# Will this change to a Trainium2 kernel pass its check?

The kernel runs 3 model parts in a row (sana, mpt1b, qwenmoe) on the 8 cores of one Trainium2 chip. It is written with Tile and Bass and kept as a source tree under src/, which a build step joins into one file. The check builds it, runs it in the instruction-level simulator with the race detector on, and compares the outputs with a reference. The source before the change passes.

## The change

~~~diff
--- a/src/common/stream.py
+++ b/src/common/stream.py
@@ -8,6 +8,7 @@
 class Stream:
     def __init__(self, kn):
         self.kn, self.tc, self.nc, self.turn = kn, kn.tc, kn.nc, 0
+        self.waiting = []
         self.ring = [kn.tc.alloc_semaphore(f"stream{i}") for i in range(RING)]
     def load(self, pieces, queue=None):
         queue = queue or self.nc.sync
@@ -21,8 +22,15 @@
                 for sem, (_, loads) in zip(sems, group):
                     for dst, src in loads:
                         queue.dma_start(out=dst, in_=src, **cut(src)).then_inc(sem, 16)
-    def hold(self, event):
-        hold(self.kn, self.nc.sync, event, "loads keep clear of the exchange")
+    def hold(self, *event):
+        hold(self.kn, self.nc.sync, self.kn[("event", *event)], "loads keep clear of the exchange")
+    def later(self, pieces):
+        self.waiting += pieces
+    def drip(self, *event, count=1):
+        now, self.waiting = self.waiting[:count], self.waiting[count:]
+        if now:
+            self.hold(*event)
+            self.load(now)
 class Weights:
     def __init__(self, kn, name, cuts, columns):
         self.cuts, self.tiles = list(zip(cuts, cuts[1:])), []
--- a/src/mpt1b/qkv.py
+++ b/src/mpt1b/qkv.py
@@ -5,12 +5,17 @@
 def prepare(kn):
     kn.keep("m_v", [P, SLOTS, COLS], BF16)
     kn.keep("m_kt", [P, HEADS, SLOTS * P], BF16)
-def project(kn, s):
+def begin(kn, s):
     accs = [kn.psum("acc", [P, COLS], F32) for _ in range(3)]
-    r = kn["m_rstd", ("x3", s)][:]
-    weights = [[kn[f"mpt1b_{n}"][k] for k in range(KT)] for n in "qkv"]
-    kn.kept["event", "m_qkv", s] = accumulate(kn, [kn["g1"][:, s, k, :] for k in range(KT)], [(a[:], w) for a, w in zip(accs, weights)])
-    qk = kn.tile("m_qk", [P, 2 * COLS], BF16)
+    multiply(kn, s, accs, range(KT // 2))
+    return accs
+def multiply(kn, s, accs, ks):
+    weights = [[kn[f"mpt1b_{n}"][k] for k in ks] for n in "qkv"]
+    outs = [(a[:], w) for a, w in zip(accs, weights)]
+    return accumulate(kn, [kn["g1"][:, s, k, :] for k in ks], outs, first=ks[0] == 0, last=ks[-1] == KT - 1)
+def finish(kn, s, accs):
+    kn.kept["event", "m_qkv", s] = multiply(kn, s, accs, range(KT // 2, KT))
+    r, qk = kn["m_rstd", ("x3", s)][:], kn.tile("m_qk", [P, 2 * COLS], BF16)
     kn.nc.vector.tensor_scalar(out=qk[:, 0:COLS], in0=accs[0][:], scalar1=r, scalar2=SCALE, op0=ALU.mult, op1=ALU.mult)
     kn.evac.scale(qk[:, COLS:], accs[1][:], r, "act")
     kn.evac.scale(kn["m_v"][:, s, :], accs[2][:], r, "act")
--- a/src/sana/down.py
+++ b/src/sana/down.py
@@ -6,7 +6,7 @@
     kn.keep("x3", [P, 4, COLS], BF16)
     kn.nc.gpsimd.memset(kn["g0"][96:P, :, HID_KT - 1, :], 1.0)
 def down(kn, s):
-    acc = project(kn, kn["g0"], kn["sana_wdown"], s, [HID_P] * (HID_KT - 1) + [HID_P + 1])
+    acc = project(kn, "down", kn["g0"], kn["sana_wdown"], s, [HID_P] * (HID_KT - 1) + [HID_P + 1])
     x3 = kn["x3"][:, s, :]
     kn.nc.vector.tensor_tensor(out=x3, in0=kn["res"][:, s, :], in1=acc[:], op=ALU.add)
     if s < 3:
--- a/src/sana/ln1.py
+++ b/src/sana/ln1.py
@@ -26,13 +26,13 @@
     return xn
 def turn(kn, chunk, slots, xs, engines):
     nc, vec, dst = kn.nc, kn["ln1_vec"], kn["g1"]
-    ps = kn.psum("tp", [P, len(chunk), 2, P], BF16)
+    ps = kn.psum("tp", [P, len(chunk), len(slots), P], BF16)
     for k in chunk:
         n = min(P, D - k * P)
         for j, xn in enumerate(xs):
             nc.tensor.transpose(out=ps[0:n, k - chunk[0], j, :], in_=xn[:, k * P : k * P + n], identity=kn.const.ident[:])
     for i, k in enumerate(chunk):
         n = min(P, D - k * P)
-        at = dst[0:n, slots[0] : slots[0] + 2, k, :]
+        at = dst[0:n, slots[0] : slots[-1] + 1, k, :]
         kn.evac.affine(at, ps[0:n, i, :, :], vec[0:n, k : k + 1], vec[0:n, KT + k : KT + k + 1], engines[i % len(engines)])
 
--- a/src/sana/loads.py
+++ b/src/sana/loads.py
@@ -1,7 +1,7 @@
 from src.common import split
-from src.common.base import CORES, P
+from src.common.base import P
 from src.common.stream import Weights
-from src.sana.config import COLS, D, FIRST, HID_KT, HID_P, HW, KT, RUNS, TWICE, head_cols
+from src.sana.config import COLS, D, FIRST, HID_KT, HID_P, HW, KT, RUNS, head_cols
 PARTS = ((slice(0, split.MAIN), split.main_cols), (slice(split.MAIN, COLS), split.tail_cols))
 def heads(kn, names, cuts):
     cols, out = head_cols(kn.pid), []
@@ -31,21 +31,12 @@
             if j == HID_KT:
                 yield t[HID_P : HID_P + 1, j - i - 1, at], b[cols].unsqueeze(0)
     return Weights(kn, "sana_wdown", cuts, COLS).pieces(loads)
-def output(kn):
+def output(kn, cuts=(0, 8, KT)):
     w = kn.ins["sana_w_o"]
-    weights = Weights(kn, "sana_wo", (0, 16, KT), COLS)
-    body, end = weights.tiles
-    for r in TWICE:
-        kn.nc.gpsimd.memset(end[16 * r : 16 * r + 16, :, :], 0.0)
     def loads(i, j, t):
         for at, of in PARTS:
-            cols = of(kn.pid)
-            for a, b in RUNS if j < KT else ():
-                src = w[FIRST[a] : FIRST[a] + HW * (b - a), cols].rearrange("(r i) n -> i r n", i=HW)
-                for c in range(2):
-                    yield t[:, 2 * a + c : 2 * b : 2, at], src[c * P : (c + 1) * P]
-            for r in range(CORES) if j == KT else ():
-                if r not in TWICE:
-                    yield t[16 * r : 16 * r + 16, :, at], w[FIRST[r] + 256 : FIRST[r] + HW, cols].rearrange("(p a) n -> p a n", a=2)
-    return weights.pieces(loads)
+            for a, b in RUNS:
+                src = w[FIRST[a] : FIRST[a] + HW * (b - a), of(kn.pid)].rearrange("(p k) n -> p k n", k=KT)
+                yield t[16 * a : 16 * b, :, at], src[:, i:j, :]
+    return Weights(kn, "sana_wo", cuts, COLS).pieces(loads)
 
--- a/src/sana/mix.py
+++ b/src/sana/mix.py
@@ -1,6 +1,8 @@
-from src.common.base import ALU, F32, P
+import concourse.bass as bass
+from src.common.base import ALU, CORES, F32, P
 from src.common.columns import send, turn
-from src.sana.config import DEN_EPS, E, HEADS, HW
+from src.common.stream import piece
+from src.sana.config import DEN_EPS, E, HEADS, HW, TWICE
 def mix(kn, s, qt):
     nc = kn.nc
     ps = kn.psum("aux", [P, HW + 16], F32)
@@ -12,11 +14,19 @@
     inv = kn.tile("den", [P, HEADS], F32)
     nc.vector.tensor_scalar(out=inv[:], in0=den, scalar1=DEN_EPS, scalar2=None, op0=ALU.add)
     nc.vector.reciprocal(out=inv[:], in_=inv[:])
+    nc.vector.tensor_tensor(out=inv[:, HEADS - 1 :], in0=inv[:, HEADS - 1 :], in1=kn["keep_last"][:], op=ALU.mult)
     out = kn["rows"].next()
     num = ps[:, 0:HW].rearrange("p (h e) -> p h e", e=E)
     by = inv[:].unsqueeze(2).to_broadcast([P, HEADS, E])
     nc.vector.tensor_tensor(out=out[:, 0:HW].rearrange("p (h e) -> p h e", e=E), in0=num, in1=by, op=ALU.mult)
     return out
 def send_mix(kn, s, rows):
-    send(kn, ("mix", s), kn["g0"][:, s], turn(kn, rows, "cols", 3, "act"), tail=E)
+    send(kn, ("mix", s), kn["g0"][:, s], turn(kn, rows[:, 0:HW], "cols", 3, "act", ways=3), spread=16)
+def prepare(kn):
+    nc, by_core = kn.nc, kn.tile("by_core", [P, CORES], F32)
+    nc.gpsimd.memset(by_core[:], 1.0)
+    for r in TWICE:
+        nc.gpsimd.memset(by_core[:, r : r + 1], 0.0)
+    keep = kn.keep("keep_last", [P, 1], F32)
+    kn.stream.load([piece(keep, (keep[:], by_core[:, bass.ds(kn.pid, 1)]))])
 
--- a/src/sana/oproj.py
+++ b/src/sana/oproj.py
@@ -14,7 +14,7 @@
     res = kn.keep("res", [P, 4, COLS], F32)
     kn.nc.gpsimd.tensor_tensor(out=res[:], in0=kn["x_own"][:], in1=kn["b_o"][:].unsqueeze(1).to_broadcast([P, 4, COLS]), op=ALU.add)
 def project_out(kn, s):
-    acc = project(kn, kn["g0"], kn["sana_wo"], s, [P] * KT)
+    acc = project(kn, "o", kn["g0"], kn["sana_wo"], s, [P] * KT)
     x2 = kn["res"][:, s, :]
     kn.nc.vector.tensor_tensor(out=x2, in0=x2, in1=acc[:], op=ALU.add)
     norm.send_stats(kn, ("x2", s), x2)
--- a/src/sana/plan.py
+++ b/src/sana/plan.py
@@ -7,6 +7,6 @@
     "sana_qt": ("b", 5120, 2), "state": ("b", 6656, 1), "key_sum": ("b", 7424, 1), "den": ("b", 7456, 2), "scaled": ("b", 7520, 1),
     "xn": ("c", 0, 2), "res": ("c", 0, 1), "x3": ("c", 4480, 1),
     "rows0": ("c", 6720, 1), "rows1": ("c", 7488, 1), "rows2": ("c", 8256, 1), "rows3": ("c", 9024, 1), "rows4": ("c", 9792, 1),
-    "sana_g_m": ("d", 0, 1), "sana_b_m": ("d", 576, 1), "x_own": ("kt", 0, 1), "b_o": ("kt", 2240, 1),
+    "by_core": ("b", 8640, 1), "keep_last": ("b", 8672, 1), "sana_g_m": ("d", 0, 1), "sana_b_m": ("d", 576, 1), "x_own": ("kt", 0, 1), "b_o": ("kt", 2240, 1),
 }
 
--- a/src/sana/project.py
+++ b/src/sana/project.py
@@ -1,8 +1,8 @@
 from src.common.base import F32, P
 from src.common.matmul import accumulate
 from src.sana.config import COLS
-def project(kn, buf, w, s, rows):
+def project(kn, name, buf, w, s, rows):
     acc = kn.psum("acc", [P, COLS], F32)
-    accumulate(kn, [buf[0:n, s, k, :] for k, n in enumerate(rows)], [(acc[:], [w[k][0:n] for k, n in enumerate(rows)])])
+    kn.kept["event", name, s] = accumulate(kn, [buf[0:n, s, k, :] for k, n in enumerate(rows)], [(acc[:], [w[k][0:n] for k, n in enumerate(rows)])])
     return acc
 
--- a/src/sana/qkv.py
+++ b/src/sana/qkv.py
@@ -15,12 +15,12 @@
     return [kn["g1"][0 : k_rows(k), s, k, :] for k in ks]
 def weights(kn, name, ks):
     return [kn[f"sana_w{name}"][k][0 : k_rows(k)] for k in ks]
-def keys_values(kn, slots, xs, engines, between=()):
+def keys_values(kn, slots, turns, between=()):
     accs = [[kn.psum("acc", [P, HW], F32) for _ in range(2)] for _ in slots]
-    ln1.turn(kn, ln1.CHUNKS[0], slots, xs, ("act", "dve"))
     for i, ks in enumerate(ln1.CHUNKS):
-        if i + 1 < len(ln1.CHUNKS):
-            ln1.turn(kn, ln1.CHUNKS[i + 1], slots, xs, engines)
+        for c in (0, 1) if i == 0 else (i + 1,):
+            for one, xs, engines in turns if c < len(ln1.CHUNKS) else ():
+                ln1.turn(kn, ln1.CHUNKS[c], one, xs, engines)
         for s, (pk, pv) in zip(slots, accs):
             outs = [(pk[:], weights(kn, "k", ks)), (pv[:], weights(kn, "v", ks))]
             accumulate(kn, operands(kn, s, ks), outs, first=i == 0, last=ks[-1] == KT - 1)
@@ -31,7 +31,7 @@
         kn.evac.copy(kn["sana_v"][:, s, :], pv[:], "dve")
 def queries(kn, s):
     pq, ks = kn.psum("acc", [P, HW], F32), range(KT)
-    accumulate(kn, operands(kn, s, ks), [(pq[:], weights(kn, "q", ks))])
+    kn.kept["event", "q", s] = accumulate(kn, operands(kn, s, ks), [(pq[:], weights(kn, "q", ks))])
     q = kn["rows"].next()
     kn.evac.relu(q[:, 0:HW], pq[:], "act")
     return q
--- a/src/sana/up.py
+++ b/src/sana/up.py
@@ -22,7 +22,7 @@
 def send_normal(kn, s, h):
     send(kn, ("h2", s), kn["g1"][:, s], turn(kn, h, "cols", 3, "act", ways=2), tail=TAIL, spread=16)
 def up(kn, s):
-    acc = project(kn, kn["g1"], kn["sana_wup"], s, [P] * 16 + [96, 97])
+    acc = project(kn, "up", kn["g1"], kn["sana_wup"], s, [P] * 16 + [96, 97])
     h = kn["rows"].next()
     kn.nc.scalar.activation(out=h[:, 0:COLS], in_=acc[:], func=ACTF.Gelu_apprx_tanh)
     return h
--- a/src/schedule.py
+++ b/src/schedule.py
@@ -13,26 +13,29 @@
 from src.sana import down, ln1, loads, mix, oproj, qkv, state, up
 def head(kn):
     load = kn.stream.load
-    load([ln1.load(kn, 0), ln1.vector_loads(kn), ln1.load(kn, 1), ln1.load(kn, 2), ln1.load(kn, 3)], kn.nc.scalar)
+    load([ln1.load(kn, 0), ln1.vector_loads(kn), ln1.load(kn, 1)], kn.nc.scalar)
     load(loads.heads(kn, "kv", (0, 4, 8, 12, 17)))
+    load([ln1.load(kn, 2), ln1.load(kn, 3)])
     load(loads.heads(kn, "q", (0, 8, 17)))
     xs = [ln1.normal(kn, s) for s in range(2)]
     vectors.turn(kn, "ln1_vec", kn["vec_rows"])
     for prepare in (ln1.bias_rows, qkv.prepare):
         prepare(kn)
     later = []
-    qkv.keys_values(kn, (0, 1), xs, ("act",), [lambda: later.append(ln1.normal(kn, 2)), lambda: later.append(ln1.normal(kn, 3))])
+    between = [lambda: later.append(ln1.normal(kn, 2)), lambda: later.append(ln1.normal(kn, 3))]
+    qkv.keys_values(kn, (0, 1), [((0,), xs[:1], ("act", "dve")), ((1,), xs[1:], ("act",))], between)
     load(oproj.residual_loads(kn))
     load(loads.output(kn))
     load(up.vector_loads(kn))
     load(loads.up(kn))
-    for prepare in (state.prepare, down.prepare, keys.prepare, attend.prepare, kn.const.attention):
+    load(loads.down(kn))
+    for prepare in (state.prepare, mix.prepare, down.prepare, keys.prepare, attend.prepare, kn.const.attention):
         prepare(kn)
-    load(loads.down(kn))
     load(norms.gain_loads(kn) + attend.slope_loads(kn))
-    load(mpt_loads.qkv(kn))
-    qkv.keys_values(kn, (2, 3), later, ("act", "dve"))
+    qkv.keys_values(kn, (2, 3), [((2, 3), later, ("act", "dve"))])
 def sana(kn):
+    drip = kn.stream.drip
+    kn.stream.later(mpt_loads.qkv(kn))
     qs, mixes = {}, {}
     qkv.prepare_rows(kn)
     oproj.residual(kn)
@@ -47,55 +50,59 @@
     mix.send_mix(kn, 2, mixes[2])
     mixes[3] = mix.mix(kn, 3, qkv.turn_queries(kn, qs[3]))
     mix.send_mix(kn, 3, mixes[3])
-    oproj.project_out(kn, 0)
-    oproj.project_out(kn, 1)
-    oproj.project_out(kn, 2)
+    for s in range(3):
+        oproj.project_out(kn, s)
+    drip("o", 1)
     up.send_normal(kn, 0, up.second_norm(kn, 0))
     oproj.project_out(kn, 3)
-    up.send_normal(kn, 1, up.second_norm(kn, 1))
-    up.send_normal(kn, 2, up.second_norm(kn, 2))
-    up.send_normal(kn, 3, up.second_norm(kn, 3))
+    drip("o", 3)
+    for s in range(1, 4):
+        up.send_normal(kn, s, up.second_norm(kn, s))
     hs = {0: up.up(kn, 0)}
     for s in range(1, 4):
         hs[s] = up.up(kn, s)
         up.send_hidden(kn, s - 1, hs[s - 1])
+    drip("up", 1)
     up.send_hidden(kn, 3, hs[3])
-    down.down(kn, 0)
-    down.down(kn, 1)
-    down.down(kn, 2)
+    drip("up", 3)
+    for s in range(3):
+        down.down(kn, s)
+    drip("down", 1)
     norms.send_normal(kn, "h1", 0, norms.first(kn, 0))
     down.down(kn, 3)
+    drip("down", 3)
     norms.send_normal(kn, "h1", 1, norms.first(kn, 1))
     norms.send_normal(kn, "h1", 2, norms.first(kn, 2))
 def mpt1b(kn):
     mpt_qkv.prepare(kn)
     mpt_oproj.prepare(kn)
-    qk, ps = {}, {}
-    qk[0] = mpt_qkv.project(kn, 0)
+    accs, ps = {0: mpt_qkv.begin(kn, 0)}, {}
+    qk = {0: mpt_qkv.finish(kn, 0, accs[0])}
     attend.slope_rows(kn)
-    kn.stream.hold(kn["event", "m_qkv", 0])
+    kn.stream.hold("m_qkv", 0)
     kn.stream.load(mpt_loads.output(kn))
     kn.stream.load(mpt_loads.up(kn))
     for s in range(3):
         if s < 2:
-            qk[s + 1] = mpt_qkv.project(kn, s + 1)
+            accs[s + 1] = mpt_qkv.begin(kn, s + 1)
         mpt_qkv.turn_qk(kn, s, qk[s])
         ps[s] = [attend.scores(kn, s, h) for h in range(2)]
-        if s:
-            attend.send_mix(kn, s - 1, ps[s - 1])
+        if s < 2:
+            qk[s + 1] = mpt_qkv.finish(kn, s + 1, accs[s + 1])
+            attend.send_mix(kn, s, ps[s])
+    mpt_oproj.project(kn, 0)
     attend.send_mix(kn, 2, ps[2])
-    for s in range(3):
+    kn.stream.later(mpt_loads.down(kn))
+    kn.stream.drip("m_o", 0, count=2)
+    for s in range(1, 3):
         mpt_oproj.project(kn, s)
+    kn.stream.drip("m_o", 2, count=2)
     for s in range(3):
         norms.send_normal(kn, "m_h2", s, norms.second(kn, s))
     hs = {0: mpt_mlp.up(kn, 0)}
-    kn.stream.hold(kn["event", "m_up", 0])
-    kn.stream.load(mpt_loads.down(kn))
+    kn.stream.drip("m_up", 0, count=4)
     kn.stream.load(keys.load(kn, i) for i in range(4))
     hs[1] = mpt_mlp.up(kn, 1)
-    for s in range(4):
-        down.send_rows(kn, s)
-        down.store(kn, s)
     mpt_mlp.turn_hidden(kn, 0, hs[0])
     mpt_mlp.down(kn, 0)
     for i, engine in enumerate(("act", "dve", "act", "dve")):
@@ -103,9 +110,12 @@
     kn.stream.load(keys.load(kn, i) for i in range(4, 8))
     kn.stream.load(q_loads.small(kn))
     kn.stream.load(q_loads.qkv(kn))
-    kn.stream.load(q_loads.values(kn))
     mpt_mlp.turn_hidden(kn, 1, hs[1])
     mpt_mlp.down(kn, 1)
+    for s in range(4):
+        down.send_rows(kn, s)
+        down.store(kn, s)
+    kn.stream.load(q_loads.values(kn))
     out.reduce(kn, 0)
     q_norm.send_normal(kn)
     hs[2] = mpt_mlp.up(kn, 2)
~~~

## Review

The change moves weight loads, splits the mpt1b projection, re-lays the sana output weight and adds a by_core tile read through a dynamic DMA. Which files make up src, so that memory placement, streams and sends can be located?

~~~text
$ wc -l src/*
    1 src/NAME
  206 src/build.py
   22 src/common/arena.py
   14 src/common/base.py
   23 src/common/columns.py
   39 src/common/consts.py
   26 src/common/evac.py
   27 src/common/exchange.py
   17 src/common/kernel.py
    6 src/common/matmul.py
   17 src/common/norm.py
    4 src/common/order.py
   16 src/common/rows.py
    9 src/common/softmax.py
   10 src/common/split.py
   37 src/common/stream.py
   11 src/common/transpose.py
   16 src/common/vectors.py
   29 src/main.py
   28 src/memory.py
   40 src/mpt1b/attend.py
    8 src/mpt1b/config.py
   18 src/mpt1b/loads.py
   32 src/mpt1b/mlp.py
   20 src/mpt1b/norms.py
   13 src/mpt1b/oproj.py
   17 src/mpt1b/out.py
   10 src/mpt1b/plan.py
   22 src/mpt1b/qkv.py
   47 src/qwenmoe/attend.py
   10 src/qwenmoe/config.py
   18 src/qwenmoe/keys.py
   22 src/qwenmoe/loads.py
   20 src/qwenmoe/norm.py
   24 src/qwenmoe/oproj.py
    6 src/qwenmoe/plan.py
   29 src/qwenmoe/qkv.py
   22 src/qwenmoe/scratch.py
   15 src/sana/config.py
   20 src/sana/down.py
   37 src/sana/ln1.py
   50 src/sana/loads.py
   21 src/sana/mix.py
   20 src/sana/oproj.py
   11 src/sana/plan.py
    7 src/sana/project.py
   39 src/sana/qkv.py
   23 src/sana/state.py
   30 src/sana/up.py
  140 src/schedule.py
 1349 total
~~~

The listing showed src/sana/plan.py with 11 lines, which the change extends by by_core and keep_last. Which offsets and copy counts do the sana tiles hold in regions a, b, c, d and kt?

~~~text
$ cat -n src/sana/plan.py | sed -n '1,11p'
1	W = 280 * 18 * 2
2	QKV = 288 * 18 * 2
3	PLACES = {
4	    "sana_wk": ("r1", 0, 1), "sana_wv": ("r1", QKV, 1), "sana_wq": ("r1", 2 * QKV, 1),
5	    "sana_wo": ("r2", 0, 1), "sana_wup": ("r2", W, 1), "sana_wdown": ("r2", 2 * W, 1),
6	    "sana_k": ("b", 0, 1), "sana_v": ("b", 2304, 1), "cols": ("b", 0, 5),
7	    "sana_qt": ("b", 5120, 2), "state": ("b", 6656, 1), "key_sum": ("b", 7424, 1), "den": ("b", 7456, 2), "scaled": ("b", 7520, 1),
8	    "xn": ("c", 0, 2), "res": ("c", 0, 1), "x3": ("c", 4480, 1),
9	    "rows0": ("c", 6720, 1), "rows1": ("c", 7488, 1), "rows2": ("c", 8256, 1), "rows3": ("c", 9024, 1), "rows4": ("c", 9792, 1),
10	    "sana_g_m": ("d", 0, 1), "sana_b_m": ("d", 576, 1), "x_own": ("kt", 0, 1), "b_o": ("kt", 2240, 1),
11	}
~~~

The listing showed src/memory.py with 28 lines. Where are the regions and the PSUM pools placed, and how large is each?

~~~text
$ cat -n src/memory.py | sed -n '1,28p'
1	from src.mpt1b.plan import PLACES as MPT1B
2	from src.qwenmoe.plan import PLACES as QWENMOE
3	from src.sana.plan import PLACES as SANA
4	REGIONS = {
5	    "g0": 20480,
6	    "g1": 20480,
7	    "x": 17920,
8	    "kt": 16384,
9	    "st": 2624,
10	    "r1": 32768,
11	    "r2": 32768,
12	    "r3": 24576,
13	    "r4": 8192,
14	    "con": 3712,
15	    "a": 8192,
16	    "b": 11264,
17	    "c": 10560,
18	    "d": 2688,
19	}
20	COMMON = {
21	    "g0": ("g0", 0, 1), "g1": ("g1", 0, 1), "x": ("x", 0, 1), "stats": ("st", 0, 1),
22	    "ident": ("con", 0, 1), "block": ("con", 256, 1), "causal": ("con", 512, 1),
23	    "vec_rows": ("con", 768, 1), "ln1_vec": ("con", 1024, 1), "ln_stats": ("con", 1184, 2),
24	    "sum16": ("con", 1440, 1), "odd16": ("con", 1472, 1), "ones": ("con", 1504, 1), "half": ("con", 1536, 1),
25	    "stat_out": ("con", 1568, 6), "mean_var": ("con", 1760, 4), "rstd": ("con", 1888, 2),
26	}
27	PLACES = COMMON | SANA | MPT1B | QWENMOE
28	BANKS = {"acc": (0, 4), "tp": (4, 2), "aux": (6, 2)}
~~~

The listing showed src/common/arena.py with 22 lines. How does the arena give out tiles from a plan entry?

~~~text
$ cat -n src/common/arena.py | sed -n '1,22p'
1	import concourse.bass as bass
2	from src.common.base import width
3	BANK = 2048
4	class Arena:
5	    def __init__(self, tc, stack, regions, places, banks):
6	        self.start, at = {}, 0
7	        for name, size in regions.items():
8	            self.start[name], at = (at, size), at + size
9	        self.places, self.banks = places, banks
10	        self.sbuf = stack.enter_context(tc.sbuf_pool(name="arena", bufs=1))
11	        self.bank = stack.enter_context(tc.tile_pool(name="banks", bufs=1, space=bass.MemoryType.PSUM))
12	    def tile(self, name, shape, dtype, part=None, at=0):
13	        region, offset, bufs = self.places[name]
14	        start, size = self.start[region]
15	        slot = -(-width(shape, dtype) // 32) * 32
16	        assert offset + at + bufs * slot <= size, f"{name}: {offset + at} + {bufs} x {slot} bytes in {region} of {size}"
17	        tag = name if part is None else f"{name}_{part}"
18	        return self.sbuf.tile(shape, dtype, name=tag, tag=tag, bufs=bufs, offset=start + offset + at)
19	    def psum(self, tag, shape, dtype):
20	        first, bufs = self.banks[tag]
21	        assert width(shape, dtype) <= BANK, f"{tag}: {shape} is more than a bank"
22	        return self.bank.tile(shape, dtype, name=tag, tag=tag, bufs=bufs, offset=first * BANK)
~~~

The arena gives each tile a fixed offset with its tag and buffer count; region b ends at 11264 bytes. What does the old mpt1b part and the rest of the schedule emit?

~~~text
$ cat -n src/schedule.py | sed -n '70,140p'
70	def mpt1b(kn):
71	    mpt_qkv.prepare(kn)
72	    mpt_oproj.prepare(kn)
73	    qk, ps = {}, {}
74	    qk[0] = mpt_qkv.project(kn, 0)
75	    attend.slope_rows(kn)
76	    kn.stream.hold(kn["event", "m_qkv", 0])
77	    kn.stream.load(mpt_loads.output(kn))
78	    kn.stream.load(mpt_loads.up(kn))
79	    for s in range(3):
80	        if s < 2:
81	            qk[s + 1] = mpt_qkv.project(kn, s + 1)
82	        mpt_qkv.turn_qk(kn, s, qk[s])
83	        ps[s] = [attend.scores(kn, s, h) for h in range(2)]
84	        if s:
85	            attend.send_mix(kn, s - 1, ps[s - 1])
86	    attend.send_mix(kn, 2, ps[2])
87	    for s in range(3):
88	        mpt_oproj.project(kn, s)
89	    for s in range(3):
90	        norms.send_normal(kn, "m_h2", s, norms.second(kn, s))
91	    hs = {0: mpt_mlp.up(kn, 0)}
92	    kn.stream.hold(kn["event", "m_up", 0])
93	    kn.stream.load(mpt_loads.down(kn))
94	    kn.stream.load(keys.load(kn, i) for i in range(4))
95	    hs[1] = mpt_mlp.up(kn, 1)
96	    for s in range(4):
97	        down.send_rows(kn, s)
98	        down.store(kn, s)
99	    mpt_mlp.turn_hidden(kn, 0, hs[0])
100	    mpt_mlp.down(kn, 0)
101	    for i, engine in enumerate(("act", "dve", "act", "dve")):
102	        keys.turn(kn, i, engine)
103	    kn.stream.load(keys.load(kn, i) for i in range(4, 8))
104	    kn.stream.load(q_loads.small(kn))
105	    kn.stream.load(q_loads.qkv(kn))
106	    kn.stream.load(q_loads.values(kn))
107	    mpt_mlp.turn_hidden(kn, 1, hs[1])
108	    mpt_mlp.down(kn, 1)
109	    out.reduce(kn, 0)
110	    q_norm.send_normal(kn)
111	    hs[2] = mpt_mlp.up(kn, 2)
112	    return hs[2]
113	def last(kn, hidden):
114	    q_qkv.project(kn)
115	    kn.stream.load(q_loads.output(kn))
116	    mpt_mlp.turn_hidden(kn, 2, hidden)
117	    q_qkv.rotate(kn)
118	    q_attend.new_score(kn)
119	    mpt_mlp.down(kn, 2)
120	    for i, engine in enumerate(("act", "dve", "act", "dve")):
121	        keys.turn(kn, 4 + i, engine)
122	    q_qkv.masked(kn)
123	    out.reduce(kn, 1)
124	    for s in range(2):
125	        out.send_rows(kn, s)
126	    scores = q_attend.scores(kn)
127	    q_attend.softmax(kn, scores)
128	    out.reduce(kn, 2)
129	    out.send_rows(kn, 2)
130	    q_attend.values(kn)
131	    q_oproj.project(kn)
132	    for s in range(3):
133	        out.store(kn, s)
134	    q_oproj.finish(kn)
135	def run(kn):
136	    with kn.tc.manual_schedule():
137	        head(kn)
138	        sana(kn)
139	        last(kn, mpt1b(kn))
140	        kn.ex.settle()
~~~

The region table and the b-region entries of sana are known. Which lines in the common directory define columns, so that sends can be followed?

~~~text
$ grep -rnE . src/common/columns.py
1:from src.common import transpose
2:from src.common.base import BF16, P
3:MAIN = "R p c t -> S p (R c) t"
4:SPREAD = "R (q k) c t -> S (R q) (k c) t"
5:TAIL = "R (p a) t -> S (R p) a t"
6:def send(kn, key, dst, cols, tail=0, spread=0):
7:    blocks = cols.shape[1] - (1 if tail else 0)
8:    if spread:
9:        n = blocks * cols.shape[0]
10:        done = [dst[0 : 8 * spread, 0 : n // spread, :]]
11:        kn.ex.send(key, done[0], cols[:, 0:blocks, :], SPREAD, sizes={"q": spread})
12:    else:
13:        done = [dst[:, 0:16, :]]
14:        kn.ex.send(key, done[0], cols[:, 0:blocks, :], MAIN)
15:    if tail:
16:        done.append(dst[0 : 4 * tail, 16:18, :])
17:        kn.ex.send(key, done[1], cols[0:tail, blocks, :], TAIL, sizes={"a": 2})
18:    kn.ex.arrived(key, done)
19:def turn(kn, rows, name, n, engine=None, ways=1):
20:    ps = transpose.blocks(kn, rows, n, ways=ways)
21:    out = kn.tile(name, list(ps.shape), BF16)
22:    kn.evac.copy(out[:], ps[:], engine)
23:    return out
~~~

The change calls turn with ways=3. How does src/common/transpose.py lay out columns for ways=3?

~~~text
$ cat -n src/common/transpose.py | sed -n '1,11p'
1	from src.common.base import BF16, P
2	def blocks(kn, src, n, rows=P, ways=1):
3	    width = P if ways == 1 else src.shape[1] // ways if n == ways else P
4	    ps = kn.psum("tp", [width, n, rows], BF16)
5	    for c in range(n):
6	        if c < ways and ways > 1:
7	            col = src[:, 0 : ways * width].rearrange("t (i c) -> t c i", c=ways)[:, c, :]
8	        else:
9	            col = src[:, c * P : (c + 1) * P]
10	        kn.nc.tensor.transpose(out=ps[:, c, :], in_=col, identity=kn.const.ident[0:rows, 0:rows])
11	    return ps
~~~

The change re-lays the sana output weight by core with HW, FIRST and RUNS, and uses TWICE in src/sana/mix.py. Which values do these carry in src/sana/config.py?

~~~text
$ cat -n src/sana/config.py | sed -n '1,15p'
1	import concourse.bass as bass
2	D = 2240
3	SLOTS = (128, 256, 384, 0)
4	KT = 18
5	HEADS, E = 9, 32
6	HW = HEADS * E
7	COLS = 280
8	FIRST = [r * 35 // 4 * E for r in range(8)]
9	RUNS = ((0, 1), (1, 5), (5, 8))
10	HID_P, HID_KT = 112, 20
11	TWICE = (0, 4)
12	EPS = 1e-5
13	DEN_EPS = 1e-6
14	def head_cols(pid):
15	    return bass.ds(((pid * 35) // 4) * E, HW)
~~~

The offsets of the sana tiles are known but not those of the later phases. Which mpt1b tiles lie in region b and in the weight regions r1 to r4, at which offsets?

~~~text
$ grep -rnE . src/mpt1b/plan.py
1:ROWS = 16 * 256 * 2
2:PLACES = {
3:    "mpt1b_q": ("r3", 0, 1), "mpt1b_k": ("r3", ROWS, 1), "mpt1b_v": ("r3", 2 * ROWS, 1), "mpt1b_o": ("r4", 0, 1),
4:    "mpt_up": ("r1", 0, 1), "mpt_down": ("r2", 0, 1),
5:    "m_qk": ("b", 0, 2), "m_v": ("b", 2048, 1), "m_kt": ("b", 3584, 1), "m_qt": ("b", 5120, 3), "m_p": ("b", 6656, 4), "m_pt": ("b", 9728, 2),
6:    "m_hid": ("b", 0, 2), "m_hid_t": ("b", 4096, 2), "m_part": ("r4", 0, 2),
7:    "m_x2": ("c", 0, 1), "y1": ("b", 9728, 3), "m_rows": ("c", 6720, 2), "m_cols": ("c", 7744, 5),
8:    "slope": ("con", 1952, 1), "slope_row": ("con", 1984, 1), "place": ("con", 2496, 1),
9:    "m_max": ("con", 3264, 4), "m_sum": ("con", 3392, 4), "m_rstd": ("con", 3520, 6), "gains": ("d", 1152, 1),
10:}
~~~

Region b holds m_p at 6656 with 4 buffers across the new bytes 8640 to 8704. The mpt1b qkv product is split into begin and finish around the scores, with three acc banks held. Which PSUM tags and tiles do scores, send_mix and the others in src/mpt1b/attend.py take?

~~~text
$ cat -n src/mpt1b/attend.py | sed -n '1,40p'
1	from src.common import softmax, transpose
2	from src.common.base import BF16, F32, P
3	from src.common.columns import send
4	from src.mpt1b.config import HEADS, SLOTS
5	ROWS = 33
6	def slope_loads(kn):
7	    slope = kn.keep("slope", [ROWS, HEADS], BF16)
8	    kn.nc.gpsimd.memset(slope[:], 0.0)
9	    return [(slope, [(slope[p : p + 1, :], kn.ins["mpt1b_slope"][:].unsqueeze(0)) for p in (0, 32)])]
10	def prepare(kn):
11	    place = kn.keep("place", [ROWS, SLOTS, P], BF16)
12	    kn.nc.gpsimd.memset(place[:], 0.0)
13	    for p, pattern in ((0, [[0, SLOTS], [1, P]]), (32, [[P, SLOTS], [0, P]])):
14	        kn.nc.gpsimd.iota(place[p : p + 1, :, :], pattern=pattern, base=0, channel_multiplier=0, allow_small_or_imprecise_dtypes=True)
15	def slope_rows(kn):
16	    row = kn.keep("slope_row", [ROWS, HEADS, P], BF16)
17	    kn.nc.vector.tensor_copy(out=row[:], in_=kn["slope"][:].unsqueeze(2).to_broadcast([ROWS, HEADS, P]))
18	def scores(kn, s, h):
19	    nc, n = kn.nc, (s + 1) * P
20	    sc = kn.psum("aux", [P, n], F32)
21	    nc.tensor.matmul(sc[:], lhsT=kn["m_qt", s][:, h, :], rhs=kn["m_kt"][:, h, 0:n], start=True, stop=False)
22	    nc.tensor.matmul(sc[:], lhsT=kn["slope_row"][:, h, :], rhs=kn["place"][:].rearrange("p a b -> p (a b)")[:, 0:n], start=False, stop=False)
23	    nc.tensor.matmul(sc[:, n - P : n], lhsT=kn.const.ident[:], rhs=kn.const.causal[:], start=False, stop=True)
24	    p = kn.tile("m_p", [P, n], BF16)
25	    softmax.rows(kn, p[:], sc[:])
26	    return p
27	def values(kn, s, h, p, out):
28	    ps = transpose.blocks(kn, p, s + 1)
29	    pt = kn.tile("m_pt", [P, s + 1, P], BF16)
30	    kn.evac.copy(pt[:], ps[:], ("act", "dve")[h])
31	    for r in range(s + 1):
32	        v = kn["m_v"][:, r, h * P : (h + 1) * P]
33	        kn.nc.tensor.matmul(out, lhsT=v, rhs=pt[:, r, :], start=r == 0, stop=r == s)
34	def send_mix(kn, s, ps):
35	    acc = kn.psum("acc", [P, HEADS, P], F32)
36	    for h, p in enumerate(ps):
37	        values(kn, s, h, p, acc[:, h, :])
38	    mix = kn.tile("m_cols", [P, HEADS, P], BF16)
39	    kn.evac.copy(mix[:], acc[:], "act")
40	    send(kn, ("m_mix", s), kn["g0"][:, s], mix)
~~~

Scores use the aux tag and leave acc alone, and send_mix takes one acc bank. The loads and pieces of the head are reordered around ln1. How do turn and normal in src/sana/ln1.py order the x tiles, xn buffers and the chunks?

~~~text
$ cat -n src/sana/ln1.py | sed -n '1,37p'
1	from src.common import norm, vectors
2	from src.common.base import ALU, BF16, F32, P
3	from src.common.stream import piece
4	from src.sana.config import D, EPS, KT, SLOTS
5	PARTS, PART = 5, 448
6	CHUNKS = tuple(range(k, min(k + 4, KT)) for k in range(0, KT, 4))
7	def load(kn, s):
8	    t = kn["x", s]
9	    return piece(t, (t[:], kn.ins["sana_x"][SLOTS[s] : SLOTS[s] + P, :]))
10	def vector_loads(kn):
11	    def rows(v):
12	        return [v[0 : 17 * P].rearrange("(k p) -> k p", p=P), v[17 * P : D]]
13	    return vectors.loads(kn, "vec_rows", rows(kn.ins["sana_g_a"]) + rows(kn.ins["sana_b_a"]))
14	def bias_rows(kn):
15	    for p in (64, 96):
16	        kn.nc.gpsimd.memset(kn["g1"][p : p + 1, :, KT - 1, :], 1.0)
17	def normal(kn, s):
18	    nc, x = kn.nc, kn["x", s]
19	    st = kn.tile("ln_stats", [P, PARTS, 6], F32)
20	    for i in range(PARTS):
21	        nc.vector.bn_stats(out=st[:, i, :], in_=x[:, i * PART : (i + 1) * PART])
22	    mv, r = norm.moments(kn, st[:].rearrange("p a b -> p (a b)")), kn.tile("rstd", [P, 1], F32)
23	    norm.rstd(kn, r[:], mv[:, 1:2], EPS)
24	    xn = kn.tile("xn", [P, D], BF16)
25	    nc.vector.tensor_scalar(out=xn[:], in0=x[:], scalar1=mv[:, 0:1], scalar2=r[:], op0=ALU.subtract, op1=ALU.mult)
26	    return xn
27	def turn(kn, chunk, slots, xs, engines):
28	    nc, vec, dst = kn.nc, kn["ln1_vec"], kn["g1"]
29	    ps = kn.psum("tp", [P, len(chunk), 2, P], BF16)
30	    for k in chunk:
31	        n = min(P, D - k * P)
32	        for j, xn in enumerate(xs):
33	            nc.tensor.transpose(out=ps[0:n, k - chunk[0], j, :], in_=xn[:, k * P : k * P + n], identity=kn.const.ident[:])
34	    for i, k in enumerate(chunk):
35	        n = min(P, D - k * P)
36	        at = dst[0:n, slots[0] : slots[0] + 2, k, :]
37	        kn.evac.affine(at, ps[0:n, i, :, :], vec[0:n, k : k + 1], vec[0:n, KT + k : KT + k + 1], engines[i % len(engines)])
~~~

The new bytes 8640 to 8704 of region b follow the tile scaled at 7520. What size has scaled, who sends with spread, and where are the between steps taken in src/sana?

~~~text
$ grep -rnE 'scaled|spread=|between|kn\.tile\(|kn\.psum\(|def (next|second_norm|mix|queries)|ways=' src/sana
src/sana/mix.py:4:def mix(kn, s, qt):
src/sana/mix.py:6:    ps = kn.psum("aux", [P, HW + 16], F32)
src/sana/mix.py:12:    inv = kn.tile("den", [P, HEADS], F32)
src/sana/project.py:5:    acc = kn.psum("acc", [P, COLS], F32)
src/sana/state.py:8:    ps = kn.psum("aux", [P, 3, 132], F32)
src/sana/plan.py:7:    "sana_qt": ("b", 5120, 2), "state": ("b", 6656, 1), "key_sum": ("b", 7424, 1), "den": ("b", 7456, 2), "scaled": ("b", 7520, 1),
src/sana/up.py:14:def second_norm(kn, s):
src/sana/up.py:16:    mv, r = norm.gathered(kn, ("x2", s)), kn.tile("rstd", [P, 1], F32)
src/sana/up.py:18:    part, h = kn.tile("scaled", [P, COLS], F32), kn["rows"].next()
src/sana/up.py:23:    send(kn, ("h2", s), kn["g1"][:, s], turn(kn, h, "cols", 3, "act", ways=2), tail=TAIL, spread=16)
src/sana/up.py:30:    send(kn, ("hid", s), kn["g0"][:, s], turn(kn, h[:, 0:COLS], "cols", 4, "dve", ways=4), spread=HID_P // 8)
src/sana/qkv.py:18:def keys_values(kn, slots, xs, engines, between=()):
src/sana/qkv.py:19:    accs = [[kn.psum("acc", [P, HW], F32) for _ in range(2)] for _ in slots]
src/sana/qkv.py:27:        for step in between[i : i + 1]:
src/sana/qkv.py:32:def queries(kn, s):
src/sana/qkv.py:33:    pq, ks = kn.psum("acc", [P, HW], F32), range(KT)
src/sana/ln1.py:19:    st = kn.tile("ln_stats", [P, PARTS, 6], F32)
src/sana/ln1.py:22:    mv, r = norm.moments(kn, st[:].rearrange("p a b -> p (a b)")), kn.tile("rstd", [P, 1], F32)
src/sana/ln1.py:24:    xn = kn.tile("xn", [P, D], BF16)
src/sana/ln1.py:29:    ps = kn.psum("tp", [P, len(chunk), 2, P], BF16)
~~~

The last lines gave scaled as [P, COLS] F32, 1120 bytes, so it ends at 7520 + 1120 = 8640, below by_core. They showed spread sends in up.py lines 23 and 30, and between steps taken at src/sana/qkv.py line 27, likely inside the chunk loop. Does the DVE evacuation behind normal(2) block the transposes that normal(2) waits for?

## Verdict

1. For slots 0 and 1, old keys_values turned chunk 0 with act and dve, and later chunks with act alone. The change gives slot 0 act and dve for every chunk.
2. CHUNKS has five chunks (ln1.py line 6). Line 27 of sana/qkv.py takes between[i : i + 1], likely in the chunk loop, so normal(2) is written after i = 0, with chunks 0 and 1 turned. xn has two buffers (plan.py line 8), so normal(2) reuses slot 0's, which chunks 2 to 4 still read.
3. run() uses manual_schedule, so each engine keeps written order. DVE waits at ln1.py line 25 for the last transpose of xs[0]. The dve evacuations of chunk 2 stand behind it. tp has two banks (memory.py line 28): chunk 2 takes both, and chunk 3 of slot 0 needs one of them, likely neither emptied while DVE waits. PE waits for DVE, DVE for PE. Act alone prevented this before.
4. by_core: bytes 8640 to 8704 lie past scaled; m_p comes later.
5. The wo rows, 18q + k, match 3(6q + k') + c. Scores use aux, so three acc banks suffice.
6. Remaining exchange ordering is not fully read. Step 3 weighs most.

Forecast: deadlock.

## The check

~~~text
tile_stack_sana_mpt1b_qwenmoe.py: 48 modules, 1216 lines
E   concourse.bass_interp.DeadlockException: Deadlock detected!
E   Tile xn_292 (needed by I-293, InstTensorScalarPtr from src/sana/ln1.py:25) is waiting for a slot of tag 'xn' (without tag= or offset=, a tile's tag is its name) of pool 'arena' (bufs=2); all of that tag's slots are held by xn_202, xn_215.
E   Tile tp_341 (needed by I-342, InstMatmult from src/sana/ln1.py:33) is waiting for a slot of tag 'tp' (without tag= or offset=, a tile's tag is its name) of pool 'banks' (bufs=2); all of that tag's slots are held by tp_294, tp_303.
E   If the tiles on a line above must be live at the same time, raise bufs= for their tag or give some of them another tag.
E   If tiles on the same bytes must be live at the same time, give one of them other bytes, for example with offset= or a larger ring window.
Core 0 deadlocked waiting for tile slot xn_292 (space=SB, bytes=573440, tag=Some("xn_arena_95")) in I-293
Core 0 deadlocked waiting for tile slot tp_341 (space=PSUM, bytes=262144, tag=Some("tp_banks_98")) in I-342
(cores stuck: [0]; every core's waits and its program are in check.log)
1 failed
~~~

## Finding the cause

The build stops with xn_292 at ln1.py line 25 and tp_341 at ln1.py line 33 waiting for slots. Where in the chunk loop of the changed src/sana/qkv.py do the between steps and the turns stand?

~~~text
$ cat -n src/sana/qkv.py | sed -n '12,39p'
12	def k_rows(k):
13	    return P if k < KT - 1 else 65
14	def operands(kn, s, ks):
15	    return [kn["g1"][0 : k_rows(k), s, k, :] for k in ks]
16	def weights(kn, name, ks):
17	    return [kn[f"sana_w{name}"][k][0 : k_rows(k)] for k in ks]
18	def keys_values(kn, slots, turns, between=()):
19	    accs = [[kn.psum("acc", [P, HW], F32) for _ in range(2)] for _ in slots]
20	    for i, ks in enumerate(ln1.CHUNKS):
21	        for c in (0, 1) if i == 0 else (i + 1,):
22	            for one, xs, engines in turns if c < len(ln1.CHUNKS) else ():
23	                ln1.turn(kn, ln1.CHUNKS[c], one, xs, engines)
24	        for s, (pk, pv) in zip(slots, accs):
25	            outs = [(pk[:], weights(kn, "k", ks)), (pv[:], weights(kn, "v", ks))]
26	            accumulate(kn, operands(kn, s, ks), outs, first=i == 0, last=ks[-1] == KT - 1)
27	        for step in between[i : i + 1]:
28	            step()
29	    for s, (pk, pv) in zip(slots, accs):
30	        kn.evac.relu(kn["sana_k"][:, s, :], pk[:], "act")
31	        kn.evac.copy(kn["sana_v"][:, s, :], pv[:], "dve")
32	def queries(kn, s):
33	    pq, ks = kn.psum("acc", [P, HW], F32), range(KT)
34	    kn.kept["event", "q", s] = accumulate(kn, operands(kn, s, ks), [(pq[:], weights(kn, "q", ks))])
35	    q = kn["rows"].next()
36	    kn.evac.relu(q[:, 0:HW], pq[:], "act")
37	    return q
38	def turn_queries(kn, q):
39	    return turn(kn, q, "sana_qt", 3, "dve")
~~~

The message says that xn_202 and xn_215 hold both xn slots while tp_294 and tp_303 hold both tp banks. Which instructions does check.log name for these tiles?

~~~text
$ grep -rnE 'xn_202|xn_215|tp_294|tp_303|tp_341|xn_292' check.log
20654:Core 0 deadlocked waiting for tile slot xn_292 (space=SB, bytes=573440, tag=Some("xn_arena_95")) in instruction I-293
20655:Core 0 deadlocked waiting for tile slot tp_341 (space=PSUM, bytes=262144, tag=Some("tp_banks_98")) in instruction I-342
20937:E   Tile xn_292 (needed by I-293, InstTensorScalarPtr from src/sana/ln1.py:25) is waiting for a slot of tag 'xn' (without tag= or offset=, a tile's tag is its name) of pool 'arena' (bufs=2); all of that tag's slots are held by xn_202, xn_215.
20938:E   Tile tp_341 (needed by I-342, InstMatmult from src/sana/ln1.py:33) is waiting for a slot of tag 'tp' (without tag= or offset=, a tile's tag is its name) of pool 'banks' (bufs=2); all of that tag's slots are held by tp_294, tp_303.
~~~

The deadlock involves the engine that empties tp. How does affine in src/common/evac.py choose DVE or ACT from the engine name?

~~~text
$ cat -n src/common/evac.py | sed -n '1,26p'
1	from src.common.base import ACTF, ALU
2	ACT_NS, DVE_NS = (200.0, 0.72), (90.0, 1.05)
3	class Evac:
4	    def __init__(self, nc):
5	        self.nc, self.busy = nc, {"act": 0.0, "dve": 0.0}
6	    def pick(self, n, engine=None):
7	        cost = {"act": ACT_NS[0] + n * ACT_NS[1], "dve": DVE_NS[0] + n * DVE_NS[1]}
8	        e = engine or min(cost, key=lambda x: self.busy[x] + cost[x])
9	        self.busy[e] += cost[e]
10	        return e
11	    def copy(self, out, in_, engine=None):
12	        if self.pick(out.free_size(), engine) == "act":
13	            return self.nc.scalar.copy(out=out, in_=in_)
14	        return self.nc.vector.tensor_copy(out=out, in_=in_)
15	    def relu(self, out, in_, engine=None):
16	        if self.pick(out.free_size(), engine) == "act":
17	            return self.nc.scalar.activation(out=out, in_=in_, func=ACTF.Relu)
18	        return self.nc.vector.tensor_scalar(out=out, in0=in_, scalar1=0.0, scalar2=None, op0=ALU.max)
19	    def scale(self, out, in_, by, engine=None):
20	        if self.pick(out.free_size(), engine) == "act":
21	            return self.nc.scalar.activation(out=out, in_=in_, func=ACTF.Copy if isinstance(by, float) else ACTF.Identity, scale=by)
22	        return self.nc.vector.tensor_scalar(out=out, in0=in_, scalar1=by, scalar2=None, op0=ALU.mult)
23	    def affine(self, out, in_, by, plus, engine=None):
24	        if self.pick(out.free_size(), engine) == "act":
25	            return self.nc.scalar.activation(out=out, in_=in_, func=ACTF.Identity, scale=by, bias=plus)
26	        return self.nc.vector.tensor_scalar(out=out, in0=in_, scalar1=by, scalar2=plus, op0=ALU.mult, op1=ALU.add)
~~~

Line 27 of src/sana/qkv.py stands inside the chunk loop, and affine goes to DVE for the name dve. Does the build pass once evacuations behind the between steps go to ACT alone?

The build names xn_292, needed by the DVE instruction I-293 of src/sana/ln1.py line 25, and tp_341, needed by the PE transpose I-342 of line 33, which likely reads xn_202. In keys_values, line 27 of src/sana/qkv.py runs normal(2) after i = 0, with chunks 0 and 1 turned; its xn tile needs the slot of xn_202, which chunks 2 to 4 still read. Under manual_schedule DVE waits there. The change's ((0,), xs[:1], ("act", "dve")) makes affine put evacuations of slot 0's chunk 2 on DVE behind that wait. Chunk 2 of slots 0 and 1 likely holds the two tp banks (tp_294, tp_303), so chunk 3 finds none. PE waits for DVE and DVE for PE. Before, chunks 1 to 4 of slots 0 and 1 used ("act",) alone.

~~~diff
--- a/src/sana/qkv.py
+++ b/src/sana/qkv.py
@@ -20,7 +20,7 @@
     for i, ks in enumerate(ln1.CHUNKS):
         for c in (0, 1) if i == 0 else (i + 1,):
             for one, xs, engines in turns if c < len(ln1.CHUNKS) else ():
-                ln1.turn(kn, ln1.CHUNKS[c], one, xs, engines)
+                ln1.turn(kn, ln1.CHUNKS[c], one, xs, engines[:1] if between and i else engines)
         for s, (pk, pv) in zip(slots, accs):
             outs = [(pk[:], weights(kn, "k", ks)), (pv[:], weights(kn, "v", ks))]
             accumulate(kn, operands(kn, s, ks), outs, first=i == 0, last=ks[-1] == KT - 1)
~~~

The cycle likely disappears: chunks 0 and 1 of slot 0 keep ACT and DVE ahead of normal(2), and chunks 2 to 4 go to ACT, so tp empties while DVE waits for xn. The kernel likely passes; by_core is the remaining doubt.

~~~text
tile_stack_sana_mpt1b_qwenmoe.py: 48 modules, 1216 lines
Relative error of output 0 in the simulator: 2.700e-03
Relative error of output 1 in the simulator: 4.009e-03
Relative error of output 2 in the simulator: 4.916e-03
1 passed
~~~

## Why

The build failed in `keys_values` of `src/sana/qkv.py`. After `i = 0`, with chunks 0 and 1 turned, line 27 writes `normal(2)`. Its DVE instruction I-293 needs an `xn` slot, but xn_202 and xn_215 held both, and the transposes of chunks 2 to 4 were still to read slot 0's `xn`. The PE transpose I-342 needed a `tp` slot, but tp_294 and tp_303 held both. The change had put some evacuations of slot 0's chunks 2 to 4 on DVE, behind `normal(2)` in written order, so PE and DVE waited for each other. The patch moved just these to ACT, and the check passed. The runs do not isolate one chunk.

To carry away: in `keys_values` for slots 0 and 1, the build held with every `tp` evacuation written after `normal(2)` on ACT, and failed with some of slot 0's on DVE.

Read before the verdict: src/sana/plan.py:1-11, src/memory.py:1-28, src/common/arena.py:1-22, src/schedule.py:70-140, src/common/transpose.py:1-11, src/sana/config.py:1-15, src/mpt1b/attend.py:1-40, src/sana/ln1.py:1-37.
